# Will this change to a Trainium2 kernel pass its check?

The kernel runs 3 model parts in a row (lintf, moonenc, read2) on the 8 cores of one Trainium2 chip. It is written with Tile and Bass and kept as a source tree under src/, which a build step joins into one file. The check builds it, runs it in the instruction-level simulator with the race detector on, and compares the outputs with a reference. The source before the change passes.

## The change

~~~diff
--- a/src/lintf/program.py
+++ b/src/lintf/program.py
@@ -16,13 +16,14 @@
     def spin(bank, count):
         warm.spin(K.pe, K.c.ident, banks.bank(K.pairs, bank), count)
     start(K)
-    spin(4, 9)
+    spin(4, 15)
+    norm1.rows(K)
+    norm1.turns(K, [0])
     norm1.columns(K)
-    spin(4, 4)
-    norm1.rows(K)
-    for i in range(3):
+    for i in (1, 2):
+        spin(7, 3)
         norm1.turns(K, [i])
-        spin(7, 3)
+    spin(7, 3)
     norm1.out_act(K, 0, range(8))
     project.sums(K, 0)
     project.elu_act(K, 0)
~~~

## Review

The change reorders the opening calls of the program: norm1.rows and norm1.turns(0) move ahead of norm1.columns, and the warm spins move and change count. This read is to show lines 1 to 70 of src/lintf/program.py: what runs before and after these calls, and which modules hold the functions?

~~~text
$ cat -n src/lintf/program.py | sed -n '1,70p'
1	from src.common import banks, exchange, warm
2	from src.common.names import AF
3	from src.lintf import merge, mix, mlp, norm1, project
4	from src.moonenc import program as moonenc
5	from src.moonenc.project import tables
6	from src.read2 import fill
7	from src.read2.config import WINDOWS
8	def start(K):
9	    K.c.make(K.pool, K.made)
10	    K.pool.memset(K.l.va[:], 1.0).then_inc(K.made, 1)
11	    K.pool.memset(K.l.state[:], 0.0).then_inc(K.made, 1)
12	    exchange.credit(K.pool, K.lm.ready, K.lm.out_ready)
13	    K.c.picker(K.nc, K.made)
14	    K.pe.wait_ge(K.made, 3)
15	def run(K):
16	    def spin(bank, count):
17	        warm.spin(K.pe, K.c.ident, banks.bank(K.pairs, bank), count)
18	    start(K)
19	    spin(4, 9)
20	    norm1.columns(K)
21	    spin(4, 4)
22	    norm1.rows(K)
23	    for i in range(3):
24	        norm1.turns(K, [i])
25	        spin(7, 3)
26	    norm1.out_act(K, 0, range(8))
27	    project.sums(K, 0)
28	    project.elu_act(K, 0)
29	    norm1.turns(K, range(3, 6))
30	    spin(7, 3)
31	    norm1.out_act(K, 1, range(4))
32	    norm1.out_dve(K, 1, range(4, 8))
33	    project.elu_dve(K, 0)
34	    project.sums(K, 1)
35	    project.elu_act(K, 1)
36	    project.elu_dve(K, 1)
37	    tables(K)
38	    mix.scores(K, lambda count: spin(6, count))
39	    mix.masked(K)
40	    mix.states(K)
41	    mix.outputs(K, lambda count: spin(5, count))
42	    mix.divided(K)
43	    mix.turned(K, lambda count: spin(5, count))
44	    merge.columns(K)
45	    merge.residual(K)
46	    spin(5, 7)
47	    merge.sums(K)
48	    spin(5, 10)
49	    merge.normed(K)
50	    merge.turned(K)
51	    merge.spread(K)
52	    moonenc.prepare(K)
53	    K.act.preload_act_table(AF.Gelu_apprx_tanh)
54	    spin(4, 19)
55	    mlp.up(K, 0)
56	    mlp.up(K, 1)
57	    for i in (0, 1):
58	        mlp.down(K, i)
59	    mlp.send(K, 0)
60	    mlp.up(K, 2)
61	    mlp.up(K, 3)
62	    for i in (2, 3):
63	        mlp.down(K, i)
64	    mlp.send(K, 1)
65	    for i in (4, 5):
66	        mlp.down(K, i)
67	        mlp.send(K, i - 2)
68	    K.act.preload_act_table(AF.Exp)
69	    mlp.bias(K)
70	    mlp.total(K, 0)
~~~

The read showed the opening calls of run: start, spin(4, 9), norm1.columns, spin(4, 4), norm1.rows, then turns and out_act, with norm1 imported from src/lintf. This read of src/lintf/norm1.py asks which tiles, engines, semaphores and PSUM banks columns, rows, turns and out_act use.

~~~text
$ cat -n src/lintf/norm1.py | sed -n '1,80p'
1	from src.common import banks, mm, norm, vectors
2	from src.common.names import AF, OP
3	from src.common.stream import RING
4	from src.lintf import config as C
5	from src.order import N
6	def columns(K):
7	    pe, act, c = K.pe, K.act, K.c
8	    for n in ("g_a", "b_a", "g_m", "b_m"):
9	        pe.wait_ge(K.ring[N["l." + n] % RING], 16 * (N["l." + n] // RING + 1))
10	    psum = banks.half(K.pairs, 3)
11	    vectors.turn(pe, c, psum, C.VEC, 4, C.D, 8).then_inc(K.vec, 1)
12	    act.wait_ge(K.vec, 1)
13	    vectors.out(act, c.cols[:, :32], psum, 4, 8).then_inc(K.vec, 1)
14	def stats(K, i):
15	    dve, L, M, n = K.dve, K.l, K.lm, N[f"l.x{i}"]
16	    dve.wait_ge(K.ring[n % RING], 16 * (n // RING + 1))
17	    norm.moments(dve, L.st[:, i % 2], L.x[:, i, :], C.D).then_inc(M.dv1, 1)
18	def rows(K):
19	    dve, pool, act, L, M = K.dve, K.pool, K.act, K.l, K.lm
20	    stats(K, 0)
21	    for i in range(C.TILES):
22	        mv, mean, var, rstd = L.mv[:, i], L.mv[:, i, 0:1], L.mv[:, i, 1:2], L.rstd[:, i : i + 1]
23	        dve.wait_ge(M.dv1, max(4 * i, 1))
24	        dve.bn_aggr(mv, L.st[:, i % 2]).then_inc(M.dv1, 1)
25	        dve.wait_ge(M.dv1, 4 * i + 2)
26	        dve.tensor_scalar(var, var, C.EPS, None, OP.add).then_inc(M.dv1, 1)
27	        pool.wait_ge(M.dv1, 4 * i + 3)
28	        norm.inverse(pool, rstd, var, K.c.half[:]).then_inc(M.po1, 1)
29	        if i < 5:
30	            stats(K, i + 1)
31	        dve.wait_ge(M.po1, i + 1)
32	        if i < 3:
33	            norm.minus(dve, L.nmr[:, i : i + 1], mean, rstd).then_inc(M.dv1, 1)
34	            act.wait_ge(M.dv1, 4 * i + 5)
35	            norm.center_act(act, L.xh[:, i, :], L.x[:, i, :], L.nmr[:, i : i + 1], rstd).then_inc(M.ac1, 1)
36	        else:
37	            dve.wait_ge(M.pe1, i - 2)
38	            norm.center(dve, L.xh[:, i % 3, :], L.x[:, i, :], mean, rstd).then_inc(M.dv1, 1)
39	def turns(K, tiles):
40	    pe, L, M = K.pe, K.l, K.lm
41	    for i in tiles:
42	        if i < 3:
43	            pe.wait_ge(M.ac1, i + 1)
44	        else:
45	            pe.wait_ge(M.dv1, min(4 * i + 5, 24))
46	        x = L.xh[:, i % 3, :].rearrange("p (c j) -> p j c", j=8)
47	        for b in range(4):
48	            if i == 3:
49	                pe.wait_ge(M.ac1, 2 * b + 5)
50	            out = banks.half(K.pairs, b)[:, :768].rearrange("p (j i c) -> p j i c", j=2, i=3)
51	            last = mm.turn(pe, K.c.ident, [(out[:, j, i % 3, :], x[:, 2 * b + j, :]) for j in range(2)])
52	        last.then_inc(M.pe1, 1)
53	def block(K, g, j):
54	    c = K.c.cols
55	    src = banks.half(K.pairs, j // 2)[:, (j % 2) * C.HALF : (j % 2 + 1) * C.HALF]
56	    return K.l.hT[:, j, g * C.HALF : (g + 1) * C.HALF], src, c[:, C.G_A[j] : C.G_A[j] + 1], c[:, C.B_A[j] : C.B_A[j] + 1]
57	def out_act(K, g, blocks):
58	    act, M = K.act, K.lm
59	    act.wait_ge(K.vec, 2)
60	    act.wait_ge(M.pe1, 3 if g == 0 else 9)
61	    for j in blocks:
62	        dst, src, gain, bias = block(K, g, j)
63	        act.activation(dst, src, AF.Identity, scale=gain, bias=bias).then_inc(M.ac1, 1)
64	def out_dve(K, g, blocks):
65	    dve, M = K.dve, K.lm
66	    dve.wait_ge(K.vec, 2)
67	    dve.wait_ge(M.pe1, 9)
68	    for j in blocks:
69	        dst, src, gain, bias = block(K, g, j)
70	        dve.tensor_scalar(dst, src, gain, bias, OP.mult, OP.add).then_inc(M.dv1, 1)
~~~

The read answered: columns turns vectors into banks.half(K.pairs, 3) and act copies them out, while turns writes halves 0 to 3, columns 0 to 767, so half 3 may now be shared while tile 0 is live. Hazards: overlap in half 3, act order against rows, and the ring waits on pe. How do banks.half and banks.bank map to memory?

~~~text
$ grep -rnE . src/common/banks.py
1:from src.common.names import BF, F32, P
2:def place(nc):
3:    return [nc.alloc_psum_tensor(f"pair{k}", [P, 2, 512], F32) for k in range(4)]
4:def bank(pairs, k):
5:    return pairs[k // 2][:, k % 2, :]
6:def half(pairs, k):
7:    return pairs[k // 2][:, k % 2, :].bitcast(BF)
~~~

The read of src/lintf/norm1.py showed that columns calls vectors.turn and vectors.out with half 3 and the arguments 4 and 8. Which columns of the half does vectors.turn write, and which ones does vectors.out read?

~~~text
$ grep -rnE . src/common/vectors.py
1:from src.common.names import AF
2:def turn(pe, c, psum, at, n, width, blocks):
3:    src = c.vec[at : at + n, :width].rearrange("v (p j) -> v j p", j=blocks)
4:    step = n + n % 2
5:    for j in range(blocks):
6:        out = psum[: width // blocks, j * step : j * step + n]
7:        last = pe.transpose(out, src[:, j, :], c.ident[at : at + n, at : at + n])
8:    return last
9:def out(act, cols, psum, n, blocks):
10:    step = n + n % 2
11:    src = psum[:, : blocks * step].rearrange("p (j v) -> p j v", v=step)[:, :, :n]
12:    return act.activation(cols.rearrange("p (j v) -> p j v", v=n), src, AF.Copy)
~~~

The read of src/lintf/program.py showed spin calling warm.spin on a bank with a count, now 15 in bank 4 and 3 in bank 7. What does warm.spin write, and does it wait on or increment a semaphore?

~~~text
$ grep -rnE . src/common/warm.py
1:from src.common.names import P
2:def spin(pe, ident, bank, count):
3:    out = bank.rearrange("p (n c) -> p n c", c=P)
4:    rhs = ident[:].unsqueeze(1).to_broadcast([P, 4, P])
5:    for _ in range(count):
6:        pe.matmul(out, ident[:], rhs, start=True, stop=True)
~~~

Bank k and half k are the same 512-column F32 bank; vectors.turn writes columns 0 to 31 of half 3 (8 blocks, step 4); warm.spin writes its bank with no semaphore. What are HALF, VEC, D, G_A and B_A in src/lintf/config.py, which block and the vector calls use?

~~~text
$ grep -rnE . src/lintf/config.py
1:D, TILES, KB, EPS = 1024, 6, 8, 1e-5
2:HALF = 384
3:OWN = 96
4:PIECES = ((0, 1), (1, 1), (2, 2), (4, 2))
5:SENDS = ((0, 2), (2, 2), (4, 1), (5, 1))
6:NEXT, LATE_N = 416, 304
7:LATE = ((5, "act"), (7, "act"), (6, "act"), (5, "act"), (7, "dve"), (6, "act"), (5, "dve"), (7, "dve"), (4, "act"), (5, "dve"), (7, "act"), (6, "act"))
8:LATE_WINDOWS = (range(0, 3), range(3, 7), range(7, 10), range(10, 12))
9:G_A, B_A, G_M, B_M = ([4 * j + v for j in range(8)] for v in range(4))
10:B_UP = 48
11:VEC, VEC_UP = 0, 64
12:ROW_O, ROW_D, ROW_QK = 0, 32, 96
~~~

HALF is 384, so block 6 reads columns 0 to 383 of half 3. The earlier results showed K.vec raised to 1 by the last vector transpose and to 2 by the act copy, with out_act and out_dve waiting for 2. Which other lines in src/ increment, clear or wait on K.vec?

~~~text
$ grep -rnE '\bvec\b|K\.ring|\bcols\b' src
src/schedule.py:23:    K.pairs, K.ring, K.c = banks.place(nc), stream.ring(tc), Consts(nc)
src/schedule.py:24:    K.made, K.vec, K.end, K.end2, K.gone, K.gone2 = (tc.alloc_semaphore(n) for n in ("made", "vec", "end", "end2", "gone", "gone2"))
src/common/stream.py:12:            queue.wait_ge(K.ring[n % RING], 16 * (n // RING))
src/common/stream.py:13:        queue.dma_start(*loads[name]).then_inc(K.ring[n % RING], 16)
src/common/consts.py:12:        self.vec = z.put("vec", [P, 1024], BF)
src/common/consts.py:13:        self.cols = z.put("cols", [P, 64], F32)
src/common/vectors.py:3:    src = c.vec[at : at + n, :width].rearrange("v (p j) -> v j p", j=blocks)
src/common/vectors.py:9:def out(act, cols, psum, n, blocks):
src/common/vectors.py:12:    return act.activation(cols.rearrange("p (j v) -> p j v", v=n), src, AF.Copy)
src/moonenc/mlp.py:9:    K.pe.wait_ge(K.ring[n % RING], 16 * (n // RING + 1))
src/moonenc/project.py:10:        pool.wait_ge(K.ring[N["m." + n] % RING], 16 * (N["m." + n] // RING + 1))
src/moonenc/project.py:11:    pool.tensor_scalar(c.turn[:, 0], c.turn_raw[:], C.SCALE, None, OP.mult).then_inc(M.vec, 1)
src/moonenc/project.py:12:    pool.tensor_copy(c.turn[:, 1], c.turn_raw[:]).then_inc(M.vec, 1)
src/moonenc/project.py:17:        pe.wait_ge(K.ring[load % RING], 16 * (load // RING + 1))
src/moonenc/project.py:40:    dve.wait_ge(T.vec, 2)
src/moonenc/plan.py:35:NAMES = ("peA", "acA", "dvA", "poA", "peB", "acB", "dvB", "sc", "mx", "ex", "tn", "evd", "eva", "va", "peC", "acC", "dvC", "poC", "vec")
src/moonenc/normed.py:31:            g = K.c.cols[: C.KP, at : at + 1]
src/moonenc/loads.py:15:            out[f"m.{n}{l}"] = c.vec[row : row + 1, : C.D], ins[n][l : l + 1, :]
src/moonenc/attend.py:9:    for out, tiles, cols in ((k0, range(3), slice(52, 104)), (k1, range(3, 6), slice(52, 104)), (q0, range(1), slice(0, 52)), (q1, range(1, 6), slice(0, 52))):
src/moonenc/attend.py:10:        pairs = [(out[:, n * P : (n + 1) * P], x[:, i, cols]) for n, i in enumerate(tiles)]
src/moonenc/program.py:9:    K.pool.memset(K.m.hM[96:, 3, :], 1.0).then_inc(K.mm.vec, 1)
src/moonenc/program.py:11:        K.pool.wait_ge(K.mm.vec, 3 + n)
src/moonenc/program.py:12:        K.pool.memset(t[:], 0.0).then_inc(K.mm.vec, 1)
src/moonenc/program.py:19:    K.pool.sem_inc(T.vec, 1)
src/moonenc/program.py:21:        e.wait_ge(T.vec, 6)
src/read2/mlp.py:8:    engine.wait_ge(K.ring[n % RING], 16 * (n // RING + 1))
src/read2/fill.py:17:        pe.wait_ge(K.ring[load % RING], 16 * (load // RING + 1))
src/read2/program.py:8:    K.pool.sem_inc(K.mm.vec, 1)
src/read2/program.py:10:        e.wait_ge(K.mm.vec, 7)
src/lintf/norm1.py:9:        pe.wait_ge(K.ring[N["l." + n] % RING], 16 * (N["l." + n] // RING + 1))
src/lintf/norm1.py:11:    vectors.turn(pe, c, psum, C.VEC, 4, C.D, 8).then_inc(K.vec, 1)
src/lintf/norm1.py:12:    act.wait_ge(K.vec, 1)
src/lintf/norm1.py:13:    vectors.out(act, c.cols[:, :32], psum, 4, 8).then_inc(K.vec, 1)
src/lintf/norm1.py:16:    dve.wait_ge(K.ring[n % RING], 16 * (n // RING + 1))
src/lintf/norm1.py:54:    c = K.c.cols
src/lintf/norm1.py:59:    act.wait_ge(K.vec, 2)
src/lintf/norm1.py:66:    dve.wait_ge(K.vec, 2)
src/lintf/mix.py:42:            rows, cols = slice(64 * h, 64 * h + 64), slice(65 * h, 65 * h + 65)
src/lintf/mix.py:43:            act.activation(L.state[rows, slots[0] : slots[-1] + 1, cols], src[rows, :, cols], AF.Copy).then_inc(M.ac2, 1)
src/lintf/mlp.py:8:    pe, act, L, M, c = K.pe, K.act, K.l, K.lm, K.c.cols
(56 lines in all)
~~~

Among the 40 of 56 lines printed, only lines 11 and 13 of src/lintf/norm1.py raise K.vec (not the vec of M, T or K.mm). The earlier results showed the vector transposes and the tile 0 transposes both on PE, with the four ring waits of columns (norm1.py lines 8-9) between them in the new order. Where in lib/concourse is the race detector defined?

~~~text
$ grep -rnE '[Rr]ace.?[Dd]etect|detect_race' lib/concourse
(library or docs, not printed)
~~~

The race_detector.pyi stub is under lib/concourse. For the ring waits on pe: which ring numbers and order do g_a, b_a, g_m, b_m and x0 to x5 get?

~~~text
$ grep -rnE . src/order.py
1:EARLY = ("l.g_a", "l.b_a", "l.g_m", "l.b_m")
2:FIRST = (
3:    "l.x0", "l.x1", "l.x2", "l.x3", "l.x4", "l.x5", "l.b_q", "l.b_k", "l.wq", "l.wk", "l.wv", "l.b_v",
4:    "l.b_o", "l.wo0", "l.wo1", "l.b_mup", "l.wu", "l.wd", "l.b_mdown",
5:    "m.g_a0", "m.g_m0", "m.g_a1", "m.g_m1", "m.b_dn",
6:)
7:OWN = ("l.xo", "m.cos", "m.sin")
8:REST = (
9:    ("lm", "land_mix", 16), ("lm", "out_mix", 16), "m.up0", "m.b_up0",
10:    ("lm", "land_h3", 16), ("lm", "out_h", 64), "r.tab0", "m.wq0", "m.wk0", "m.wv0",
11:    ("lm", "land_p3", 16), ("lm", "out_p", 64), "m.wo0", "r.tab1",
12:    ("mm", "land_qkv0", 16), ("mm", "out_qkv0", 32), "m.dn0", "m.wq1", "m.wk1", "m.wv1",
13:    ("mm", "land_mix0", 16), ("mm", "out_mix0", 16), "r.tab2", ("mm", "peC", 3), "m.wo1", ("mm", "peC", 8), "m.up1", "m.b_up1",
14:    ("mm", "land_qkv1", 16), ("mm", "out_qkv1", 32), "m.dn1", "r.tab3",
15:    ("mm", "land_mix1", 16), ("mm", "out_mix1", 16), "r.tab4", "r.tab5", "r.gate", "r.up", "r.wd", "r.g_m", "r.g_out",
16:)
17:N = {name: n for n, name in enumerate(EARLY + FIRST + OWN + tuple(x for x in REST if isinstance(x, str)))}
~~~

Printed lines answered: loads 0 to 3 are the four vectors, x0 to x5 are 4 to 9. The grep in lib/concourse pointed to race_detector.pyi, class RaceDetector at line 112. What order does the first part of this stub require of accesses to PSUM?

~~~text
$ cat -n lib/concourse/race_detector.pyi | sed -n '1,72p'
(library or docs, not printed)
~~~

The stub orders PSUM by bank and quadrant between engines. src/schedule.py was named by an earlier grep at lines 23 and 24. In which order do the engines get their programs, and on which queue do the loads of the four vectors and x0 to x5 run?

~~~text
$ cat -n src/schedule.py | sed -n '1,70p'
1	from types import SimpleNamespace
2	from src import order
3	from src.common import banks, exchange, stream
4	from src.common.consts import Consts
5	from src.common.names import AF, BF
6	from src.lintf import loads as lintf_loads
7	from src.lintf import program as lintf
8	from src.lintf.plan import Marks as LintfMarks
9	from src.lintf.plan import Plan as LintfPlan
10	from src.moonenc import loads as moonenc_loads
11	from src.moonenc import program as moonenc
12	from src.moonenc.plan import Marks as MoonencMarks
13	from src.moonenc.plan import Plan as MoonencPlan
14	from src.read2 import fill
15	from src.read2 import loads as read2_loads
16	from src.read2 import program as read2
17	from src.read2.config import FILL
18	from src.read2.plan import Marks as Read2Marks
19	from src.read2.plan import Plan as Read2Plan
20	def setup(tc, ins):
21	    nc = tc.nc
22	    K = SimpleNamespace(tc=tc, nc=nc, pe=nc.tensor, act=nc.scalar, dve=nc.vector, pool=nc.gpsimd, sp=nc.sync)
23	    K.pairs, K.ring, K.c = banks.place(nc), stream.ring(tc), Consts(nc)
24	    K.made, K.vec, K.end, K.end2, K.gone, K.gone2 = (tc.alloc_semaphore(n) for n in ("made", "vec", "end", "end2", "gone", "gone2"))
25	    K.l, K.lm = LintfPlan(nc), LintfMarks(tc)
26	    K.m, K.mm = MoonencPlan(nc, K.l.y), MoonencMarks(tc)
27	    K.r, K.rm = Read2Plan(nc, K.m.y), Read2Marks(tc)
28	    K.ins = {n: {k[len(n) + 1 :]: v for k, v in ins.items() if k.startswith(n + "_")} for n in ("lintf", "moonenc", "read2")}
29	    return K
30	def weights(K):
31	    loads = lintf_loads.loads(K.l, K.c, K.ins["lintf"]) | moonenc_loads.loads(K.m, K.c, K.ins["moonenc"]) | read2_loads.loads(K.r, K.ins["read2"])
32	    stream.run(K.act, K, order.EARLY, order.N, loads)
33	    stream.run(K.sp, K, order.FIRST, order.N, loads)
34	    pid = K.sp.partition_id()
35	    loads |= lintf_loads.own(K.l, K.ins["lintf"], pid) | moonenc_loads.own(K.c, K.ins["moonenc"], pid)
36	    stream.run(K.sp, K, order.OWN + order.REST, order.N, loads)
37	def spread_results(K, y0, y1):
38	    K.pool.wait_ge(K.rm.land_h2, 16)
39	    exchange.gather(K.pool, y0[:, :, :], K.l.y[:], K.rm.land_y0, K.rm.sent, "R p f -> S R p f")
40	    exchange.gather(K.pool, y1[:, :, :], K.m.y[:], K.rm.land_y1, K.rm.sent, "R p f -> S R p f")
41	    K.sp.wait_ge(K.rm.land_y0, 16)
42	    K.sp.wait_ge(K.rm.land_y1, 16)
43	    K.sp.sem_inc(K.gone, 1)
44	def placed(K):
45	    own = [getattr(K.r, n) for n in K.r.READOUT]
46	    found = []
47	    for plan in (K.c, K.l, K.m, K.r):
48	        for v in vars(plan).values():
49	            found += v if isinstance(v, list) else list(v.values()) if isinstance(v, dict) else [v]
50	    found = [t for t in found if hasattr(t, "alloc_name") and all(t is not o for o in own)]
51	    both = [K.c.ident, K.r.h2A, K.r.tab, K.r.tabT, K.r.tab4, *K.pairs]
52	    results = [K.l.y, K.m.y]
53	    layers = [t[:] for t in found + K.pairs if all(t is not y for y in results)]
54	    return layers, [t[:] for t in results], [t[:] for t in own + both if t is not K.r.finA]
55	def run(tc, ins, outs):
56	    K = setup(tc, ins)
57	    nc = tc.nc
58	    y = [nc.dram_tensor(f"y{n}_all", [8, 96, width], BF) for n, width in ((0, 1024), (1, 416))]
59	    layers, results, readout_only = placed(K)
60	    with tc.tile_critical(name="layers", done={(K.end, 1): layers, (K.gone, 1): [t[:, :, :] for t in y] + results}):
61	        K.act.preload_act_table(AF.Exp)
62	        weights(K)
63	        lintf.run(K)
64	        moonenc.run(K)
65	        read2.enter(K)
66	        fill.wait_all(K, K.pool, len(FILL))
67	        K.pool.sem_inc(K.end, 1)
68	        spread_results(K, *y)
69	    for n in range(2):
70	        nc.sync.dma_start(outs[n].rearrange("(i s r) c -> s i r c", s=8, r=16), y[n][:, :, :].rearrange("s (i r) c -> s i r c", r=16))
~~~

The lines showed that act issues the four vector loads ahead of lintf.run. Does the run report the bank 3 conflict?

## Verdict

1. The change puts norm1.rows and turns(0) ahead of norm1.columns. On act, the three centers (norm1.py 34-35) now precede the vector copy (12-13).
2. Before, the copy out of half 3 preceded the centers on act, so the PE wait for ac1 >= 1 (line 43) also covered that copy before turns wrote half 3.
3. Now turns 1 and 2 wait for ac1 >= 2 and 3. Both counts come from centers ahead of the copy, and the copy raises K.vec, for which PE has no wait in norm1.py. Between the vector transposes and turns(1), PE has only a spin. The act read of half 3 and the PE writes of turns 1 and 2 are unordered. Their columns differ (0-31 against 128-383 and 512-767), yet the detector stub requires order between two engines per bank and quadrant, whether or not their bytes overlap.
4. Vector transposes also overwrite columns 0-31 of tile 0 (0-127, half 3). Block 6, columns 0-383, would read vectors: wrong values, if the run reached the comparison.
5. Deadlock: the vector loads are issued by act before lintf.run; center 0 needs no PE; DVE tile 3 needs pe1 >= 1 from turns(0). No cycle was found.
6. The unordered bank access weighs most: the detector should stop the run before the comparison. Data race.

Forecast: data race.

## The check

~~~text
tile_stack_lintf_moonenc_read2.py: 41 modules, 1687 lines
E   concourse.bass_interp.WorkerRaceCondition: Worker process crashed during simulation: 1 (exit code 1), 2 (exit code 1), 3 (exit code 1), 4 (exit code 1), 5 (exit code 1), 6 (exit code 1), 7 (exit code 1), 8 (exit code 1)
E   Worker 1 raised bass_rust.PsumBankConflict: PSUM bank conflict (core 0): Activation READ(pair1) and the earlier PE WRITE(pair1) both use PSUM bank 3, partitions 0-31, and nothing orders them: the earlier instruction is PE instruction #42 and engine Activation is only synchronized with PE instructions through #31. Two engines may not access one 2048-byte PSUM bank within the same 32-partition quadrant at the same time, reads included and whether or not their bytes overlap (here partitions 0-127 on PE and 0-127 on Activation): the bank is one single-ported RAM per partition and the hardware does not arbitrate. On trn2 the NEFF runs to completion and NRT reports TRAINIUM_NC_ERROR_TYPE_PSUM_COLLISION (NRT_EXEC_COMPLETED_WITH_ERR, code 1004), a colliding read can return corrupted data and a colliding Activation or DVE write is mostly dropped; measured for every pairing of a PE write, an Activation read or write and a DVE read or write in one block, clean across quadrants and across banks. Order the two with a semaphore wait, or put them on different banks. (neuron-cc's scheduler fence
E   Prior Instruction I-462 :  PE Matmult out=[dt.bfloat16@pair1_set+1536:[[2048, 128], [1, 128]]] in=[dt.bfloat16@timed_kernel/c_ident_94_set:[[128, 128], [1, 128]], dt.bfloat16@timed_kernel/l_xh_106_set+1031:[[3072, 128], [8, 128]]] start_tensor_calc=True stop_tensor_calc=True is_transpose=True tile_size=(128, 128) tile_position=(0, 0)  update:S[l_pe1]++1 layer=timed_kernel
E   Current Instruction I-450 : ACT Activation wait:S[vec]>=1 out=[dt.float32@timed_kernel/c_cols_100_set:[[64, 128], [1, 32]]] in=[dt.bfloat16@pair1_set+1024:[[2048, 128], [1, 32]], 0, 1, 0] func=ActivationFunctionType.Copy  update:S[vec]++1 layer=timed_kernel
E   Prior WRITE AP: PhysicalAccessPattern(ap=[[2048, 128], [1, 128]], offset=1536, dtype=dt.bfloat16, dynamic_ap_info=None, memref='pair1', memsetref='pair1_set', shape_register=None, bass_ap=None)
E   Current READ AP: PhysicalAccessPattern(ap=[[2048, 128], [1, 32]], offset=1024, dtype=dt.bfloat16, dynamic_ap_info=None, memref='pair1', memsetref='pair1_set', shape_register=None, bass_ap=None)
E   Prior Instruction Traceback:
E     File "test_sim_stack_lintf_moonenc_read2.py", line 1161, in test_tile_stack_lintf_moonenc_read2
E       _rtest()
E     File "test_sim_stack_lintf_moonenc_read2.py", line 867, in test_tile_stack_lintf_moonenc_read2
E       _ret = tile_stack_lintf_moonenc_read2_kernel(tc, ins, outs)
E     File "src/main.py:12, in tile_stack_lintf_moonenc_read2_kernel
E       schedule__run(tc, ins, outs)
E     File "src/schedule.py:63, in schedule__run
E       lintf_program__run(K)
E     File "src/lintf/program.py:25, in lintf_program__run
E       lintf_norm1__turns(K, [i])
E     File "src/lintf/norm1.py:51, in lintf_norm1__turns
E       last = common_mm__turn(pe, K.c.ident, [(out[:, j, i % 3, :], x[:, 2 * b + j, :]) for j in range(2)])
E     File "src/common/mm.py:9, in common_mm__turn
E       last = pe.transpose(out, src, ident[:rows, :rows])
E   Current Instruction Traceback:
E     File "test_sim_stack_lintf_moonenc_read2.py", line 1161, in test_tile_stack_lintf_moonenc_read2
E       _rtest()
E     File "test_sim_stack_lintf_moonenc_read2.py", line 867, in test_tile_stack_lintf_moonenc_read2
E       _ret = tile_stack_lintf_moonenc_read2_kernel(tc, ins, outs)
E     File "src/main.py:12, in tile_stack_lintf_moonenc_read2_kernel
E       schedule__run(tc, ins, outs)
E     File "src/schedule.py:63, in schedule__run
E       lintf_program__run(K)
E     File "src/lintf/program.py:22, in lintf_program__run
E       lintf_norm1__columns(K)
E     File "src/lintf/norm1.py:13, in lintf_norm1__columns
E       common_vectors__out(act, c.cols[:, :32], psum, 4, 8).then_inc(K.vec, 1)
E     File "src/common/vectors.py:12, in common_vectors__out
E       return act.activation(cols.rearrange("p (j v) -> p j v", v=n), src, common_names__AF.Copy)
E   (The other workers' errors are in this exception's `raised`, and on stderr.)
1 failed
~~~

## Finding the cause

The run reported the bank 3 conflict between the vector copy at norm1.py line 13 and a PE transpose of turns at program.py line 25. A bank that turns does not write could cure both the conflict and the overwrite of tile 0. Which banks does src/lintf/project.py hold in BANKS, and on what does PE wait before it writes them?

~~~text
$ cat -n src/lintf/project.py | sed -n '1,45p'
1	from src.common import banks
2	from src.common.names import AF, OP, P
3	from src.common.stream import RING
4	from src.lintf import config as C
5	from src.order import N
6	BANKS = ((4, 5, 6), (7, 4, 5))
7	def wait_block(K, g, j):
8	    if g == 0:
9	        K.pe.wait_ge(K.lm.ac1, 4 + j)
10	    elif j < 4:
11	        K.pe.wait_ge(K.lm.ac1, 16 + j)
12	    else:
13	        K.pe.wait_ge(K.lm.dv1, 21 + j)
14	def sums(K, g):
15	    pe, L, M = K.pe, K.l, K.lm
16	    q, k, v = (banks.bank(K.pairs, b)[:, : C.HALF] for b in BANKS[g])
17	    at = slice(g * C.HALF, (g + 1) * C.HALF)
18	    row = slice(C.ROW_QK, C.ROW_QK + 1)
19	    ones = K.c.ones[row, :].unsqueeze(1).to_broadcast([1, 3, P])
20	    if g == 0:
21	        for n in ("b_q", "b_k", "wq", "wk", "wv"):
22	            pe.wait_ge(K.ring[N["l." + n] % RING], 16 * (N["l." + n] // RING + 1))
23	    order = range(C.KB) if g == 0 else (4, 0, 5, 1, 6, 2, 7, 3)
24	    steps = [(j, s) for j in order for s in "qkv"] if g == 0 else [(j, s) for w in ("qk", "v") for j in order for s in w]
25	    for j, s in steps:
26	        start, stop = j == order[0], j == order[-1]
27	        if g == 1 and start and s != "q":
28	            pe.wait_ge(M.dv1, 29 if s == "k" else 30)
29	        if start and s != "v":
30	            out, at_row = (q, 0) if s == "q" else (k, P)
31	            pe.matmul(out.rearrange("p (i t) -> p i t", i=3), K.c.rows[row, at_row : at_row + P], ones, start=True, stop=False)
32	        if s == "q":
33	            wait_block(K, g, j)
34	            last = pe.matmul(q, L.wq[:, j, :], L.hT[:, j, at], start=False, stop=stop)
35	        elif s == "k":
36	            last = pe.matmul(k, L.wk[:, j, :], L.hT[:, j, at], start=False, stop=stop)
37	        else:
38	            for i in range(3):
39	                tok = slice(g * C.HALF + i * P, g * C.HALF + (i + 1) * P)
40	                last = pe.matmul(v[:, i * P : (i + 1) * P], L.hT[:, j, tok], L.wv[:, j, :], start=start and i == 0, stop=stop, skip_group_check=True)
41	        if stop:
42	            last.then_inc(M.pe1, 1)
43	def elu_act(K, g):
44	    act, L, M = K.act, K.l, K.lm
45	    for n in range(2):
~~~

BANKS is (4, 5, 6) for group 0. PE's line 31 matmul writes bank 4 ahead of wait_block, so bank 4 would be unguarded; bank 6 (v) is first written after the wait for ac1 >= 4, a count raised by out_act behind the vector copy on act. Does the check pass with the vectors in half 6?

PsumBankConflict names the act Copy of norm1.py line 13, reading columns 0-31 of half 3, and a PE transpose of turns called at program.py line 25, writing the same bank at element 1536 of pair1 (column 512 of half 3, tile 1). The change put rows ahead of columns, so on act the three centers precede the copy. The waits of turns 1 and 2 for ac1 >= 2 and 3 are met by centers, and no PE wait ahead of those turns covers the copy. The same order lets the vector transposes overwrite columns 0-31 of tile 0 in half 3, which a wait alone would not cure. Half 6 separates them: project.sums first writes bank 6 at line 40, after ac1 >= 4 (line 9), raised on act behind the copy.

~~~diff
--- a/src/lintf/norm1.py
+++ b/src/lintf/norm1.py
@@ -7,7 +7,7 @@
     pe, act, c = K.pe, K.act, K.c
     for n in ("g_a", "b_a", "g_m", "b_m"):
         pe.wait_ge(K.ring[N["l." + n] % RING], 16 * (N["l." + n] // RING + 1))
-    psum = banks.half(K.pairs, 3)
+    psum = banks.half(K.pairs, 6)
     vectors.turn(pe, c, psum, C.VEC, 4, C.D, 8).then_inc(K.vec, 1)
     act.wait_ge(K.vec, 1)
     vectors.out(act, c.cols[:, :32], psum, 4, 8).then_inc(K.vec, 1)
~~~

The check likely passes: bank 6 has no other user in lintf until project.sums writes v, behind the wait for ac1 >= 4, and tile 0 of half 3 stays intact. The remaining risk is a semaphore report on ring slots 0 to 3, judged unlikely.

~~~text
tile_stack_lintf_moonenc_read2.py: 41 modules, 1687 lines
Relative error of output 0 in the simulator: 3.094e-03
Relative error of output 1 in the simulator: 3.559e-03
Relative error of output 2 in the simulator: 8.780e-03
1 passed
~~~

## Why

In the changed src/lintf/program.py, norm1.rows precedes norm1.columns, so on act the three centers of src/lintf/norm1.py, which raise ac1, precede the Copy that reads the vectors from half 3. Turns 1 and 2 wait for ac1 >= 2 and 3, which those centers meet, so nothing ordered their PE transposes into half 3 against the Copy. The run raised PsumBankConflict on bank 3, in pair1, between that Copy and a transpose of turn 1. By the column offsets, the vector transposes also fall on part of tile 0; no run isolates this. With the vectors in half 6, the check passed.

In both versions that passed, the next PE write into the vectors' bank followed a wait for an ac1 count raised behind the Copy; in the failing one, the awaited count was raised ahead of it.

Read before the verdict: src/lintf/program.py:1-70, src/lintf/norm1.py:1-80, lib/concourse/race_detector.pyi:1-72, src/schedule.py:1-70.
